# Will this change to a Trainium2 kernel pass its check?

The kernel runs 3 model parts in a row (nomic, lumina, bloom560) on the 8 cores of one Trainium2 chip. It is written with Tile and Bass and kept as a source tree under src/, which a build step joins into one file. The check builds it, runs it in the instruction-level simulator with the race detector on, and compares the outputs with a reference. The source before the change passes.

## The change

~~~diff
--- a/src/common/attention.py
+++ b/src/common/attention.py
@@ -22,7 +22,7 @@
         self.env, self.pre, self.nt, self.nr, self.heads, self.roles, self.mix, self.group = env, pre, nt, nr, heads, roles, mix, group
         self.kv, self.qn = env.sb(pre + "kv"), env.sb(pre + "qn")
         self.kT, self.qT, self.qA = (env.sb("att." + n)[:, :, 0:w] for n, w in (("kT", nr * P), ("qT", nt * P), ("qA", nt * P)))
-        self.pt, self.pv = {}, None
+        self.pt, self.pv, self.s, self.top = {}, None, None, {}
         env.nc.gpsimd.memset(self.kv[:, :, :, E:A], 1.0)
     def flip(self, out, source, i, n, height, engine):
         t = self.env.ps(self.roles["tr0"], [height, n, self.heads, P], BF, self.pre + "tr")
@@ -40,13 +40,22 @@
         for j in range(self.nt):
             pe.transpose(self.env, t[:, j, :], self.qn[:, j, h, :])
         pe.copy(self.env, "dve", self.qA[0:A, h, :], t[:].rearrange("a n p -> a (n p)"))
-    def row_max(self, h, t, role):
-        env, r = self.env, self.nr * P
-        s = env.ps(self.roles[role], [P, r], F32, self.pre + "s")
-        for j in range(0, r, 512):
-            n = min(512, r - j)
-            env.nc.tensor.matmul(s[:, j : j + n], lhsT=self.qT[:, h, t * P : (t + 1) * P], rhs=self.kT[:, h, j : j + n], start=True, stop=True)
-        env.nc.vector.reduce_max(out=self.qn[:, t, h, E:A], in_=s[:], axis=AX.X, negate=True)
+    def row_max(self, h, t, part, role):
+        env, r, tops = self.env, self.nr * P, self.tops(h)
+        if part == 0:
+            self.s = env.ps(self.roles[role], [P, -(-r // 512), 512], F32, self.pre + "s")
+        lo, hi = ((0, 512), (512, r))[part]
+        for j in range(lo, hi, 512):
+            n, rhs = min(512, r - j), self.kT[:, h, j : min(j + 512, r)]
+            env.nc.tensor.matmul(self.s[:, j // 512, 0:n], lhsT=self.qT[:, h, t * P : (t + 1) * P], rhs=rhs, start=True, stop=True)
+        flat = self.s[:].rearrange("p a b -> p (a b)")
+        env.nc.vector.reduce_max(out=tops[:, t, part : part + 1], in_=flat[:, lo:hi], axis=AX.X, negate=True)
+        if t == self.nt - 1 and part == 1:
+            env.nc.vector.tensor_tensor(out=self.qn[:, :, h, E:A], in0=tops[:, :, 0:1], in1=tops[:, :, 1:2], op=ALU.min)
+    def tops(self, h):
+        if h not in self.top:
+            self.top[h] = columns(self.env)[:, 0 : 2 * self.nt].rearrange("p (t a) -> p t a", a=2)
+        return self.top[h]
     def weights(self, h, r):
         env, n = self.env, self.nt * P // 2
         self.pt[h, r] = pt = env.arena.next(self.pre + "PT")
@@ -72,22 +81,25 @@
             out = self.mix[:, a * n : (a + 1) * n, h * E : (h + 1) * E]
             v.tensor_tensor(out=out, in0=sums[:, a, :, 0:E], in1=inv[:, a].unsqueeze(2).to_broadcast([P, n, E]), op=ALU.mult)
     def run(self, beside=lambda h, r: None):
-        for t in range(self.nt):
-            self.row_max(0, t, "s0")
+        parts = [(t, part) for t in range(self.nt) for part in range(2)]
+        for t, part in parts:
+            self.row_max(0, t, part, "s0")
         self.flip_shifted(0)
         steps = [(h, r) for h in range(self.heads) for r in range(self.nr)]
         for i in range(len(steps) + LAG):
             if i < len(steps):
                 h, r = steps[i]
                 if r == 0:
-                    tops = [(self.row_max, h + 1, t, "s") for t in range(self.nt)] if h + 1 < self.heads else []
+                    todo = [(self.row_max, h + 1, t, part, "s") for t, part in parts] if h + 1 < self.heads else []
                 self.weights(h, r)
-                spread(tops, self.nr - r - 2)
+                spread(todo, 2 * (self.nr - r) - 2)
                 beside(h, r)
             if i >= LAG:
                 self.values(*steps[i - LAG])
                 if steps[i - LAG][1] == self.nr - 1:
                     self.divide(steps[i - LAG][0])
-            if i < len(steps) and r == self.nr - 1 and h + 1 < self.heads:
-                self.flip_shifted(h + 1)
+            if i < len(steps):
+                spread(todo, 2 * (self.nr - r) - 3)
+                if r == self.nr - 1 and h + 1 < self.heads:
+                    self.flip_shifted(h + 1)
 
--- a/src/common/exchange.py
+++ b/src/common/exchange.py
@@ -2,15 +2,15 @@
 class Exchange:
     def __init__(self, env):
         self.env, self.tc = env, env.tc
-    def _send(self, moves, how):
-        with self.tc.collective(replica_groups=EVERYONE, shared_outs=[d for d, _, _ in moves], sems=1) as cc:
+    def _send(self, moves, how, stream):
+        with self.tc.collective(replica_groups=EVERYONE, shared_outs=[d for d, _, _ in moves], sems=1, stream=stream) as cc:
             (sem,) = cc.sems
             total = 0
             for dst, src, pattern in moves:
                 total += cc.remote_dma_broadcast_einops(dst, src, remote_sem=sem, **{how: pattern})
             cc.wait_inc(sem, total, acquire=[d for d, _, _ in moves])
-    def gather(self, *moves):
-        self._send(moves, "repeat")
-    def scatter(self, *moves):
-        self._send(moves, "rearrange")
+    def gather(self, *moves, stream=None):
+        self._send(moves, "repeat", stream)
+    def scatter(self, *moves, stream=None):
+        self._send(moves, "rearrange", stream)
 
--- a/src/common/order.py
+++ b/src/common/order.py
@@ -1,5 +1,5 @@
 def spread(calls, steps):
-    n = -(-len(calls) // (steps + 1)) if steps >= 0 else len(calls)
+    n = -(-len(calls) // (steps + 1)) if steps > 0 else len(calls)
     for _ in range(n):
         f, *args = calls.pop(0)
         f(*args)
--- a/src/lumina/mix.py
+++ b/src/lumina/mix.py
@@ -13,7 +13,7 @@
             pe.transpose(env, t[:, i, :], mix[:, i, lo:hi])
         pe.copy(env, "act" if a else "dve", s[0:n, :, a, :], t[:])
     env.exchange.scatter((env.sb("l.recv")[:], s[:], "R p S a c -> S p a R c"))
-def project(env):
+def project(env, beside):
     nc, r, wide = env.nc, env.sb("l.recv"), env.sb("l.wide")
     y = env.ps(plan.PROJ, [P, 3, 512], F32, "l.proj")
     for i in range(4):
@@ -33,6 +33,7 @@
     norms.inverse_std(env, c[:, 26:27], c[:, 25:26], c[:, 27:28], EPS)
     nc.scalar.copy(t[:], x1[:])
     norms.affine(env, h[:], t[:], c[:, 24:25], c[:, 26:27], wide[:, 2, :], wide[:, 1, :])
+    beside()
     for i in range(2):
         ps = env.ps(plan.ROWT, [P, KC // 2, P], BF, "l.rowt")
         for k in range(KC // 2):
--- a/src/lumina/modulate.py
+++ b/src/lumina/modulate.py
@@ -1,7 +1,7 @@
 from src.common import pe
 from src.common.types import ACT, ALU, BF, F32, P
 from src.lumina import plan
-from src.lumina.config import KC
+from src.lumina.config import KC, MODS
 def start(env):
     nc, rows = env.nc, env.sb("l.rows")
     nc.gpsimd.dma_start(out=rows[:, 0, :], in_=env.ins["lumina_cond"].rearrange("o (k p) -> (o k) p", p=P))
@@ -30,19 +30,20 @@
             env.stream.done(f"l.wmod{k // 2}")
     mod = env.sb("l.mod")
     nc.vector.tensor_tensor(out=mod[:], in0=ps[:], in1=bias, op=ALU.add)
-    env.exchange.gather((env.sb("l.modall")[:], mod[:], "R p b -> S p R b"))
+    env.exchange.gather((env.sb("l.modall")[:], mod[:], "R p b -> S p R b"), stream="mod")
 def column(env, m):
     return env.sb("l.modall")[:].rearrange("p r b -> p (r b)")[:, m * KC : (m + 1) * KC]
-def widen(env, m):
-    nc, wide, ident = env.nc, env.sb("l.wide"), env.consts.ident[:].unsqueeze(1).to_broadcast([P, 4, P])
-    for j in range(0, KC, 4):
-        d = env.arena.next("l.diag")
-        nc.vector.tensor_tensor(out=d[:], in0=ident, in1=column(env, m)[:, j : j + 4].unsqueeze(2).to_broadcast([P, 4, P]), op=ALU.mult)
-        ps = env.ps(plan.WIDE, [P, 4 * P], F32, "l.widen")
-        nc.tensor.matmul(ps[:], lhsT=env.consts.ones[:], rhs=d[:].rearrange("p a b -> p (a b)"), start=True, stop=True)
-        out = wide[:, m - 2, j * P : (j + 4) * P]
-        if m == 4:
-            nc.vector.tensor_scalar(out=out, in0=ps[:], scalar1=1.0, scalar2=None, op0=ALU.add)
-        else:
-            pe.copy(env, "act", out, ps[:])
+def widen(env):
+    nc, f, rows = env.nc, env.sb("l.modf"), env.sb("l.modrows")
+    nc.gpsimd.tensor_copy(f[:], env.sb("l.modall")[:].rearrange("p r b -> p (r b)"))
+    four = f[:, 4 * KC : 5 * KC]
+    nc.gpsimd.tensor_scalar(out=four, in0=four, scalar1=1.0, scalar2=None, op0=ALU.add)
+    ps = env.ps(plan.WIDE, [MODS * KC, P], F32, "l.widen")
+    nc.tensor.transpose(ps[:], f[:], env.sb("l.identf")[:])
+    pe.copy(env, "act", rows[:], ps[:])
+    dram = nc.dram_tensor("l_mods", [MODS * KC, P], BF)
+    nc.gpsimd.dma_start(out=dram[:, :], in_=rows[:])
+    flat = dram[:, :].rearrange("(m c) p -> m (c p)", m=MODS)
+    for m in range(2, MODS):
+        nc.gpsimd.dma_start(out=env.sb("l.wide")[:, m - 2, :], in_=flat[m, :].partition_broadcast(P))
 
--- a/src/lumina/plan.py
+++ b/src/lumina/plan.py
@@ -3,8 +3,8 @@
 from src.common.stages import L_ATT, L_FFN, L_MIX, L_OUT, L_QKV, N_FFN, N_LOAD, N_MIX, N_OUT
 from src.common.stream import Load
 from src.common.types import BF, F32, P
-from src.lumina.config import BLOCK, D, HEADS, HIDDEN, KC, KZ, NR, NT
-COND, MOD, BIAS, WIDE = (7, 1, 1), (0, 1, 1), (4, 2, 1), (6, 1, 2)
+from src.lumina.config import BLOCK, D, HEADS, HIDDEN, KC, KZ, MODS, NR, NT
+COND, MOD, BIAS, WIDE, WARM = (7, 1, 1), (0, 1, 1), (4, 2, 1), (6, 1, 1), (5, 1, 1)
 QKV, TR0 = (0, 2, 2), (6, 1, 2)
 ATT = {"s0": (0, 2, 3), "s": (0, 2, 1), "st": (2, 2, 2), "pv": (6, 2, 1), "tr": (0, 1, 1), "tr0": TR0}
 MIXT = (6, 1, 2)
@@ -17,9 +17,11 @@
         Buffer("l.rows", [KC, 2, P], BF, N_LOAD, N_MIX),
         Buffer("l.mod", [P, 9], F32, N_LOAD, N_MIX),
         Buffer("l.modall", [P, 8, 9], F32, N_LOAD, L_QKV),
+        Buffer("l.identf", [P, P], F32, N_MIX, N_FFN),
         Buffer("l.mod0", [P, KC], BF, N_FFN, L_QKV),
-        Buffer("l.diag", [P, 4, P], BF, N_FFN, N_FFN, copies=2),
-        Buffer("l.wide", [P, 4, D], BF, N_FFN, L_OUT),
+        Buffer("l.modrows", [MODS * KC, P], BF, N_FFN, N_FFN),
+        Buffer("l.modf", [P, MODS * KC], F32, N_MIX, N_FFN),
+        Buffer("l.wide", [P, 4, D], BF, L_QKV, L_OUT),
         Buffer("l.wf", [P, KZ, w], BF, N_FFN, L_QKV),
         Buffer("l.brow", [1, w], BF, N_FFN, L_QKV),
         Buffer("l.fold", [P, w], BF, N_FFN, N_FFN, copies=2),
@@ -30,7 +32,7 @@
         Buffer("l.z", [P, 8, KZ, P], BF, N_OUT, L_QKV),
         Buffer("l.raw", [P, 2, 2, HEADS, 64], BF, L_QKV, L_QKV, copies=2),
         Buffer("l.sq", [P, 2, 2, HEADS, 64], BF, L_QKV, L_QKV, copies=2),
-        Buffer("l.rope", [P, 2, HEADS, 64], BF, L_QKV, L_QKV, copies=4),
+        Buffer("l.rope", [P, 4, HEADS, 64], BF, L_QKV, L_QKV, copies=2),
         Buffer("l.mix", [P, NT, HEADS * 64], BF, L_ATT, L_MIX),
         Buffer("l.send", [P, 8, 2, P], BF, L_ATT, L_MIX),
         Buffer("l.recv", [P, 2, 8, P], BF, L_ATT, L_MIX),
--- a/src/lumina/qkv.py
+++ b/src/lumina/qkv.py
@@ -23,13 +23,15 @@
     v.tensor_scalar(out=var, in0=var, scalar1=1.0 / 64, scalar2=EPS, op0=ALU.mult, op1=ALU.add)
     rsqrt(env, var, rstd, tmp)
     return rstd
-def turn(env, att, i, j, raw, rstd):
-    v, x = env.nc.vector, raw[:, j]
+def turn(env, att, i, raw, rstd):
+    v, x = env.nc.vector, raw.rearrange("p i a h e -> p (i a) h e")
     a, b = (env.arena.next("l.rope")[:] for _ in range(2))
-    rope.turn(v, x, x, env.sb("l.cc")[:, i + j], env.sb("l.ss")[:, i + j], a, b)
-    for which, out in enumerate((att.kv[:, i + j, 0:HEADS, 0:64], att.qn[:, i + j, :, 0:64])):
-        at = (2 * j + which) * HEADS
-        v.tensor_tensor(out=out, in0=x[:, which], in1=rstd[:, at : at + HEADS].unsqueeze(2).to_broadcast([P, HEADS, 64]), op=ALU.mult)
+    cc, ss = (env.sb(n)[:, i : i + GROUP].rearrange("p i a e -> p (i a) e") for n in ("l.cc", "l.ss"))
+    rope.turn(v, x, x, cc, ss, a, b)
+    scale = rstd.rearrange("p (i a h) -> p i a h", i=GROUP, a=2)
+    for which, out in enumerate((att.kv[:, i : i + GROUP, 0:HEADS, 0:64], att.qn[:, i : i + GROUP, :, 0:64])):
+        by = scale[:, :, which].unsqueeze(3).to_broadcast([P, GROUP, HEADS, 64])
+        v.tensor_tensor(out=out, in0=raw[:, :, which], in1=by, op=ALU.mult)
 def run(env, att):
     for i in range(0, NR + GROUP, GROUP):
         if i < NR:
@@ -37,9 +39,8 @@
             for j in range(GROUP):
                 project(env, att, i + j, raw[:, j], sq[:, j])
             rstd = scales(env, raw[:], sq[:])
-            for j in range(GROUP):
-                turn(env, att, i, j, raw[:], rstd)
+            turn(env, att, i, raw[:], rstd)
         if i:
-            att.flip_queries(i - GROUP, GROUP)
+            att.flip_queries(i - GROUP, GROUP, "act")
             att.flip_keys(i - GROUP, GROUP)
 
--- a/src/schedule.py
+++ b/src/schedule.py
@@ -1,5 +1,6 @@
 from contextlib import ExitStack
 from concourse import mybir
+from concourse.masks import make_identity
 from src.bloom560 import attend as battend
 from src.bloom560 import cache
 from src.bloom560 import ffn as bffn
@@ -47,6 +48,7 @@
         modulate.start(env)
         nload.start_rows(env)
         fold.tables_start(env)
+        make_identity(env.nc, env.sb("l.identf")[:])
         loads = lplan.early_loads(ins) + nplan.loads(ins) + lplan.loads(ins, bplan.cache_loads(ins)) + bplan.loads(ins) + lplan.last_load()
         env.stream = Stream(env, loads, "ring")
         env.stream.pump()
@@ -56,21 +58,28 @@
             bloom(env)
 def nomic(env, att):
     pe.warm(env, nplan.WARM, 12, "n.warm")
+    nqkv.run(env, att)
     modulate.condition(env)
-    nqkv.run(env, att)
     att.run()
     nmix.send(env)
     modulate.own_part(env)
     fold.tables(env)
-    nmix.project(env, lambda: fold.bias(env))
+    pe.warm(env, nplan.WARM, 12, "n.warm")
+    nmix.project(env, lambda: beside_norm(env))
     for b in range(nffn.BLOCKS):
         nffn.up(env, b)
         beside_nomic(env, b)
     rows.main_norm(env, nffn.down(env), env.sb("n.hm")[:], env.sb("n.ym")[:], 2)
     nfinish.hand_over(env, lconfig.EPS, env.sb("l.z"))
+    env.stream.hold("l.wo0", env.sb("l.z"))
     for q in range(4):
         nffn.up_extra(env, q)
-    rows.extra_norm(env, nffn.down_extra(env)[:], env.sb("n.hx")[:], env.sb("n.yx")[:], 2)
+    y = nffn.down_extra(env)
+    pe.warm(env, nplan.WARM, 14, "n.warm")
+    rows.extra_norm(env, y[:], env.sb("n.hx")[:], env.sb("n.yx")[:], 2)
+def beside_norm(env):
+    fold.bias(env)
+    pe.warm(env, nplan.WARM, 6, "n.warm")
 def beside_nomic(env, b):
     if b == 0:
         nmix.project_extra(env)
@@ -79,15 +88,17 @@
     if 1 <= b <= 3:
         fold.weights(env, 2 * b - 2)
         fold.weights(env, 2 * b - 1)
-    if b > 3:
-        modulate.widen(env, b - 2)
+    if b == 4:
+        modulate.widen(env)
 def lumina(env):
     att = attention.Attention(env, "l.", lconfig.NT, lconfig.NR, lconfig.HEADS, lplan.ATT, env.sb("l.mix"), 4)
     lqkv.run(env, att)
     nfinish.store(env)
     att.run()
     lmix.send(env)
-    lmix.project(env)
+    env.stream.hold("b.k", env.sb("l.recv"))
+    pe.warm(env, lplan.WARM, 18, "l.warm")
+    lmix.project(env, lambda: pe.warm(env, lplan.WARM, 26, "l.warm"))
     cache.start(env)
     lfinish.finish(env, lffn.run(env, lambda b: beside_lumina(env, b)))
     bqkv.send_tokens(env, env.sb("l.y"))
~~~

## Review

The diff moves modulate.condition after nqkv.run in nomic() and adds make_identity, two hold calls and several warm calls in src/schedule.py. What does the order of calls around those hunks look like before the change, and which stage names or arenas are opened there?

~~~text
$ cat -n src/schedule.py | sed -n '24,100p'
24	from src.nomic import finish as nfinish
25	from src.nomic import load as nload
26	from src.nomic import mix as nmix
27	from src.nomic import plan as nplan
28	from src.nomic import qkv as nqkv
29	from src.nomic import rows
30	from src.nomic.config import HEADS, NR, NT
31	LIMIT = 206 * 1024
32	BY_HAND = {mybir.EngineType.PE, mybir.EngineType.DVE, mybir.EngineType.Activation}
33	RING = 112 * 1024
34	def run(env):
35	    with ExitStack() as stack:
36	        buffers = consts.buffers(LAST) + small.buffers(LAST) + segments.buffers(LAST) + attention.shared(HEADS, nconfig.ROWS, lconfig.ROWS, L_ATT) + [Buffer("ring", [P, RING // 2], BF, 0, LAST)]
37	        buffers += nplan.buffers() + lplan.buffers(LAST) + bplan.buffers()
38	        env.arena = Arena(stack, env.tc, buffers, LIMIT)
39	        env.pid = env.nc.partition_id()
40	        env.consts = Consts(env)
41	        attention.clear(env)
42	        env.exchange = Exchange(env)
43	        ins = env.ins
44	        att = attention.Attention(env, "n.", NT, NR, HEADS, nplan.ATT, env.sb("n.mix"), NT)
45	        nload.start(env)
46	        segments.start(env)
47	        modulate.start(env)
48	        nload.start_rows(env)
49	        fold.tables_start(env)
50	        loads = lplan.early_loads(ins) + nplan.loads(ins) + lplan.loads(ins, bplan.cache_loads(ins)) + bplan.loads(ins) + lplan.last_load()
51	        env.stream = Stream(env, loads, "ring")
52	        env.stream.pump()
53	        with env.tc.manual_schedule(engines=BY_HAND):
54	            nomic(env, att)
55	            lumina(env)
56	            bloom(env)
57	def nomic(env, att):
58	    pe.warm(env, nplan.WARM, 12, "n.warm")
59	    modulate.condition(env)
60	    nqkv.run(env, att)
61	    att.run()
62	    nmix.send(env)
63	    modulate.own_part(env)
64	    fold.tables(env)
65	    nmix.project(env, lambda: fold.bias(env))
66	    for b in range(nffn.BLOCKS):
67	        nffn.up(env, b)
68	        beside_nomic(env, b)
69	    rows.main_norm(env, nffn.down(env), env.sb("n.hm")[:], env.sb("n.ym")[:], 2)
70	    nfinish.hand_over(env, lconfig.EPS, env.sb("l.z"))
71	    for q in range(4):
72	        nffn.up_extra(env, q)
73	    rows.extra_norm(env, nffn.down_extra(env)[:], env.sb("n.hx")[:], env.sb("n.yx")[:], 2)
74	def beside_nomic(env, b):
75	    if b == 0:
76	        nmix.project_extra(env)
77	    elif b == 2:
78	        nmix.flip_extra(env)
79	    if 1 <= b <= 3:
80	        fold.weights(env, 2 * b - 2)
81	        fold.weights(env, 2 * b - 1)
82	    if b > 3:
83	        modulate.widen(env, b - 2)
84	def lumina(env):
85	    att = attention.Attention(env, "l.", lconfig.NT, lconfig.NR, lconfig.HEADS, lplan.ATT, env.sb("l.mix"), 4)
86	    lqkv.run(env, att)
87	    nfinish.store(env)
88	    att.run()
89	    lmix.send(env)
90	    lmix.project(env)
91	    cache.start(env)
92	    lfinish.finish(env, lffn.run(env, lambda b: beside_lumina(env, b)))
93	    bqkv.send_tokens(env, env.sb("l.y"))
94	    lfinish.store(env)
95	def beside_lumina(env, b):
96	    if b == 2:
97	        cache.tables(env)
98	    for i in range(3 * (b - 3), min(3 * (b - 2), 16)):
99	        if i >= 0:
100	            cache.flip_keys(env, i)
~~~

Lines 57-83 show that widen runs inside the FFN loop; the diff writes l.identf right after line 49, before the manual schedule of line 53. The plan hunk starts l.wide only at L_QKV and l.identf at N_MIX. How does Arena, built on line 38, place a Buffer from its stages, and does it open tiles by stage or by first use?

~~~text
$ cat -n src/common/arena.py | sed -n '1,70p'
1	import random
2	from bisect import insort
3	from src.common.types import BANK, size_of
4	ALIGN = 64
5	class Buffer:
6	    def __init__(self, name, shape, dtype, first, last, copies=1):
7	        self.name, self.shape, self.dtype, self.first, self.last, self.copies = name, list(shape), dtype, first, last, copies
8	        self.size = -(-size_of(shape, dtype) // ALIGN) * ALIGN
9	        self.offset = None
10	    @property
11	    def total(self):
12	        return self.size * self.copies
13	    def overlaps(self, other):
14	        return self.first <= other.last and other.first <= self.last
15	def first_fit(order):
16	    placed, top = [], 0
17	    for b in order:
18	        at = 0
19	        for start, p in placed:
20	            if p.overlaps(b):
21	                if at + b.total <= start:
22	                    break
23	                at = max(at, start + p.total)
24	        insort(placed, (at, b), key=lambda x: x[0])
25	        top = max(top, at + b.total)
26	    return top, placed
27	def pack(buffers, limit, tries=300):
28	    rng, best = random.Random(1), None
29	    for i in range(tries):
30	        order = sorted(buffers, key=lambda b: -b.total * (rng.uniform(0.3, 1) if i else 1))
31	        best = min(best or (1 << 30, None), first_fit(order), key=lambda x: x[0])
32	        if best[0] <= limit:
33	            break
34	    assert best[0] <= limit, f"SBUF plan needs {best[0]} bytes of {limit}"
35	    for at, b in best[1]:
36	        b.offset = at
37	    return best[0]
38	class Arena:
39	    def __init__(self, stack, tc, buffers, limit):
40	        self.used = pack(buffers, limit)
41	        self.plan = {b.name: b for b in buffers}
42	        assert len(self.plan) == len(buffers), "two buffers have one name"
43	        self.sbuf = stack.enter_context(tc.sbuf_pool(name="arena", bufs=1))
44	        self.psum = stack.enter_context(tc.psum_pool(name="banks", bufs=1))
45	        self.turn, self.kept, self.serial = {}, {}, 0
46	    def fresh(self, name, copy=0, shape=None, dtype=None):
47	        b = self.plan[name]
48	        self.serial += 1
49	        return self.sbuf.tile(shape or b.shape, dtype or b.dtype, name=f"{name.replace('.', '_')}_{self.serial}", offset=b.offset + copy * b.size)
50	    def one(self, name, copy=0):
51	        if (name, copy) not in self.kept:
52	            self.kept[name, copy] = self.fresh(name, copy)
53	        return self.kept[name, copy]
54	    def next(self, name):
55	        i = self.turn.get(name, 0)
56	        self.turn[name] = (i + 1) % self.plan[name].copies
57	        return self.fresh(name, i)
58	    def bytes_at(self, name, offset, shape, dtype):
59	        b = self.plan[name]
60	        assert offset + size_of(shape, dtype) <= b.total, (name, offset, shape)
61	        self.serial += 1
62	        return self.sbuf.tile(shape, dtype, name=f"{name.replace('.', '_')}_{self.serial}", offset=b.offset + offset)
63	    def bank(self, role, shape, dtype, tag):
64	        first, banks, tiles = role
65	        i = self.turn.get(role, 0)
66	        self.turn[role] = (i + 1) % tiles
67	        assert size_of(shape, dtype) <= banks * BANK, (tag, shape)
68	        self.serial += 1
69	        return self.psum.tile(shape, dtype, name=f"{tag.replace('.', '_')}_{self.serial}", offset=(first + i * banks) * BANK)
~~~

Line 14 decides sharing by stage intervals alone, line 50 creates tiles at first use at a fixed offset, so a tile used outside its interval may land on live bytes. Hazard A: l.wide written before L_QKV. Hazard B: l.identf written before N_MIX. Which stage numbers hold, and which buffers of every plan are live around those stages?

~~~text
$ grep -rnE 'Buffer\(|^(N_|L_|B_)|^KEEP|LAST\b.*=|BLOCKS =|^[A-Z_, ]+ = (range|[0-9])' src
src/bloom560/config.py:1:B, D, PAST, HEADS, HIDDEN, EPS = 16, 1024, 512, 2, 512, 1e-5
src/bloom560/config.py:5:G_A, B_A, B_O, G_M, B_M, B_DOWN, B_Q, B_K, B_V, B_UP, VECS = 0, 8, 16, 24, 32, 40, 48, 49, 50, 51, 55
src/bloom560/plan.py:12:        Buffer("b.k", [P, B, HEADS, C, 64], BF, L_MIX, B_ATT),
src/bloom560/plan.py:13:        Buffer("b.v", [P, B, HEADS, C, 64], BF, L_MIX, B_ATT),
src/bloom560/plan.py:14:        Buffer("b.rows", [VECS, P], BF, L_MIX, L_FFN),
src/bloom560/plan.py:15:        Buffer("b.vec", [P, VECS], F32, L_FFN, B_OUT),
src/bloom560/plan.py:16:        Buffer("b.slope", [ROWS, 1], BF, L_MIX, L_FFN),
src/bloom560/plan.py:17:        Buffer("b.alibi", [ROWS, PAST], F32, L_FFN, B_ATT),
src/bloom560/plan.py:18:        Buffer("b.sel", [ROWS, P], BF, L_FFN, B_ATT),
src/bloom560/plan.py:19:        Buffer("b.stack", [ROWS, B], BF, L_FFN, B_ATT),
src/bloom560/plan.py:20:        Buffer("b.qz", [P, B, ROWS], BF, L_FFN, B_ATT),
src/bloom560/plan.py:21:        Buffer("b.pz", [P, ROWS], BF, L_FFN, B_ATT),
src/bloom560/plan.py:22:        Buffer("b.x0", wide, BF, L_OUT, L_OUT),
src/bloom560/plan.py:23:        Buffer("b.xall", [P, 8, KC * B], BF, L_OUT, B_MIX),
src/bloom560/plan.py:24:        Buffer("b.f32", wide, F32, B_QKV, B_OUT, copies=6),
src/bloom560/plan.py:25:        Buffer("b.x1", wide, F32, B_MIX, B_OUT),
src/bloom560/plan.py:26:        Buffer("b.sq", wide, BF, B_QKV, B_FFN, copies=2),
src/bloom560/plan.py:27:        Buffer("b.h", wide, BF, B_QKV, B_FFN),
src/bloom560/plan.py:28:        Buffer("b.qkv", [P, 3, B], F32, B_QKV, B_ATT),
src/bloom560/plan.py:29:        Buffer("b.s", [ROWS, PAST + 1], F32, B_ATT, B_ATT, copies=2),
src/bloom560/plan.py:30:        Buffer("b.p", [ROWS, PAST + 1], BF, B_ATT, B_ATT),
src/bloom560/plan.py:31:        Buffer("b.pT", [P, C, ROWS], BF, B_ATT, B_ATT),
src/bloom560/plan.py:32:        Buffer("b.d", [ROWS, B], BF, B_ATT, B_ATT),
src/bloom560/plan.py:33:        Buffer("b.mix", [P, B], BF, B_ATT, B_MIX),
src/bloom560/plan.py:34:        Buffer("b.mixall", [P, 8, B], BF, L_OUT, B_MIX),
src/bloom560/plan.py:35:        Buffer("b.hid", [P, HIDDEN // P, B], BF, B_FFN, B_FFN),
src/bloom560/plan.py:36:        Buffer("b.part", wide, F32, B_FFN, B_OUT),
src/bloom560/plan.py:37:        Buffer("b.parts", [P, 8, KC * B], F32, L_OUT, B_OUT),
src/bloom560/plan.py:38:        Buffer("b.y", wide, BF, B_OUT, B_OUT),
src/bloom560/plan.py:39:        Buffer("b.out", [B, KC, P], BF, B_OUT, B_OUT),
src/bloom560/ffn.py:7:CUBE, ROOT = 0.044715, 0.7978845608028654
src/schedule.py:31:LIMIT = 206 * 1024
src/schedule.py:33:RING = 112 * 1024
src/schedule.py:36:        buffers = consts.buffers(LAST) + small.buffers(LAST) + segments.buffers(LAST) + attention.shared(HEADS, nconfig.ROWS, lconfig.ROWS, L_ATT) + [Buffer("ring", [P, RING // 2], BF, 0, LAST)]
src/common/stages.py:1:N_LOAD, N_QKV, N_ATT, N_MIX, N_FFN, N_OUT, L_QKV, L_ATT, L_MIX, L_FFN, L_OUT, B_QKV, B_ATT, B_MIX, B_FFN, B_OUT = range(16)
src/common/stages.py:2:LAST = B_OUT
src/common/arena.py:4:ALIGN = 64
src/common/stream.py:2:LANES = 10
src/common/small.py:3:WIDTH = 48
src/common/small.py:5:    return [Buffer("c.small", [P, WIDTH], F32, 0, last, copies=12)]
(127 lines in all)
~~~

The output was cut at 40 of 127 lines, so the Lumina and Nomic plans did not show; src/common/stages.py line 1 orders N_LOAD, N_QKV, N_ATT, N_MIX, N_FFN, N_OUT, L_QKV. The diff edits src/lumina/plan.py, so which Lumina buffers share stages with l.identf, l.modf and l.wide?

~~~text
$ cat -n src/lumina/plan.py | sed -n '1,80p'
1	from src.common import attention
2	from src.common.arena import Buffer
3	from src.common.stages import L_ATT, L_FFN, L_MIX, L_OUT, L_QKV, N_FFN, N_LOAD, N_MIX, N_OUT
4	from src.common.stream import Load
5	from src.common.types import BF, F32, P
6	from src.lumina.config import BLOCK, D, HEADS, HIDDEN, KC, KZ, NR, NT
7	COND, MOD, BIAS, WIDE = (7, 1, 1), (0, 1, 1), (4, 2, 1), (6, 1, 2)
8	QKV, TR0 = (0, 2, 2), (6, 1, 2)
9	ATT = {"s0": (0, 2, 3), "s": (0, 2, 1), "st": (2, 2, 2), "pv": (6, 2, 1), "tr": (0, 1, 1), "tr0": TR0}
10	MIXT = (6, 1, 2)
11	PROJ, ROWT = (0, 3, 1), (3, 1, 2)
12	GATE, UP, HIDT, DOWN = (0, 1, 2), (2, 1, 2), (4, 1, 1), (5, 3, 1)
13	def buffers(last):
14	    w = 3 * HEADS * 64
15	    return attention.buffers("l.", NT, NR, HEADS, L_QKV, L_ATT) + [
16	        Buffer("l.cond", [P, 64], BF, N_LOAD, N_MIX),
17	        Buffer("l.rows", [KC, 2, P], BF, N_LOAD, N_MIX),
18	        Buffer("l.mod", [P, 9], F32, N_LOAD, N_MIX),
19	        Buffer("l.modall", [P, 8, 9], F32, N_LOAD, L_QKV),
20	        Buffer("l.mod0", [P, KC], BF, N_FFN, L_QKV),
21	        Buffer("l.diag", [P, 4, P], BF, N_FFN, N_FFN, copies=2),
22	        Buffer("l.wide", [P, 4, D], BF, N_FFN, L_OUT),
23	        Buffer("l.wf", [P, KZ, w], BF, N_FFN, L_QKV),
24	        Buffer("l.brow", [1, w], BF, N_FFN, L_QKV),
25	        Buffer("l.fold", [P, w], BF, N_FFN, N_FFN, copies=2),
26	        Buffer("l.angles", [P, 2, NR, 32], BF, N_LOAD, N_FFN),
27	        Buffer("l.gains", [P, 2, 64], BF, N_LOAD, N_FFN),
28	        Buffer("l.cc", [P, NR, 2, 64], BF, N_FFN, L_QKV),
29	        Buffer("l.ss", [P, NR, 2, 64], BF, N_FFN, L_QKV),
30	        Buffer("l.z", [P, 8, KZ, P], BF, N_OUT, L_QKV),
31	        Buffer("l.raw", [P, 2, 2, HEADS, 64], BF, L_QKV, L_QKV, copies=2),
32	        Buffer("l.sq", [P, 2, 2, HEADS, 64], BF, L_QKV, L_QKV, copies=2),
33	        Buffer("l.rope", [P, 2, HEADS, 64], BF, L_QKV, L_QKV, copies=4),
34	        Buffer("l.mix", [P, NT, HEADS * 64], BF, L_ATT, L_MIX),
35	        Buffer("l.send", [P, 8, 2, P], BF, L_ATT, L_MIX),
36	        Buffer("l.recv", [P, 2, 8, P], BF, L_ATT, L_MIX),
37	        Buffer("l.x1", [P, D], F32, L_MIX, L_OUT),
38	        Buffer("l.h", [P, D], BF, L_MIX, L_MIX),
39	        Buffer("l.ln", [P, D], F32, L_MIX, L_OUT),
40	        Buffer("l.hT", [P, KC, P], BF, L_MIX, L_FFN),
41	        Buffer("l.hid", [P, BLOCK], BF, L_FFN, L_FFN, copies=2),
42	        Buffer("l.hidT", [P, HIDDEN // P, P], BF, L_FFN, L_FFN),
43	        Buffer("l.th", [P, BLOCK], BF, L_FFN, L_FFN, copies=2),
44	        Buffer("l.tmp", [P, BLOCK], F32, L_FFN, L_FFN, copies=2),
45	        Buffer("l.y", [P, D], BF, L_OUT, last),
46	    ]
47	def chunks(w, row, n):
48	    return w[row : row + n * P, :].rearrange("(k p) c -> p k c", p=P)
49	def early_loads(ins):
50	    mod = ins["lumina_w_mod"]
51	    out = [Load(f"l.wmod{i}", [P, 2, 9 * P], BF, [(lambda t: t[:], chunks(mod, 2 * i * P, 2))]) for i in range(KC // 2)]
52	    parts = []
53	    for i, n in enumerate(("k", "q", "v")):
54	        parts.append((lambda t, i=i: t[:, :, i * 192 : (i + 1) * 192], chunks(ins["lumina_w_" + n], 0, KC)))
55	    return out + [Load("l.wqkv", [P, KC, 3 * HEADS * 64], BF, parts)]
56	def loads(ins, between):
57	    wo = ins["lumina_w_o"].rearrange("(r q) c -> q r c", q=HEADS * 64)
58	    out = []
59	    for i in range(4):
60	        two = slice(2 * i, 2 * i + 2)
61	        out.append(Load(f"l.wo{i}", [P, 2, 2, D], BF, [(lambda t: t[:, 0], wo[0:P, two]), (lambda t: t[0:64, 1], wo[P:, two])]))
62	    n = HIDDEN // BLOCK
63	    for b in range(n + 1):
64	        if b < n:
65	            cols = slice(b * BLOCK, (b + 1) * BLOCK)
66	            out += [Load(f"l.{w}{b}", [P, KC, BLOCK], BF, [(lambda t: t[:], chunks(ins["lumina_w_" + w], 0, KC)[:, :, cols])]) for w in ("gate", "up")]
67	        if b > 0:
68	            out += between if b == 2 else []
69	            out.append(Load(f"l.down{b - 1}", [P, 4, D], BF, [(lambda t: t[:], chunks(ins["lumina_w_down"], (b - 1) * BLOCK, 4))]))
70	    return out
71	def last_load():
72	    return [Load("l.all", [P, 8, D], BF, [])]
~~~

src/common/stages.py line 1 ranks N_LOAD below N_MIX and N_FFN below L_QKV. Which Nomic buffers, listed in the plan that src/schedule.py line 37 adds, live in stages before N_MIX and in N_FFN or N_OUT, and so may be placed on the bytes of l.identf, l.modf or l.wide?

~~~text
$ grep -rnE 'Buffer\(|import|^[A-Z]' src/nomic/plan.py
1:from src.common import attention, segments
2:from src.common.arena import Buffer
3:from src.common.stages import L_MIX, L_QKV, N_ATT, N_FFN, N_LOAD, N_MIX, N_OUT, N_QKV
4:from src.common.stream import Load
5:from src.common.types import BF, F32, P
6:from src.nomic.config import BLOCK, D, EXTRA, GROUPS, HEADS, HIDDEN, KC, MAIN, NR, NT, ROWS
7:QKV, XT, TR0, WARM = (0, 2, 2), (4, 1, 2), (6, 1, 2), (7, 1, 1)
8:ATT = {"s0": (0, 3, 2), "s": (0, 3, 1), "st": (3, 2, 2), "pv": (7, 1, 1), "tr": (0, 1, 1), "tr0": TR0}
9:MIXT = (5, 1, 2)
10:PROJ_MAIN, PROJ_EXTRA, ROWT, SHARE = (0, 2, 1), (7, 1, 1), (2, 1, 1), (6, 1, 1)
11:GATE, UP, DOWN_MAIN = (0, 1, 2), (2, 1, 2), (4, 2, 1)
12:ZT = (6, 1, 1)
13:X_GATE, X_UP, X_DOWN = (0, 1, 2), (2, 1, 2), (4, 1, 1)
14:WO_PAD = 1536
18:        Buffer("n.xin", [P, NR, D], BF, N_LOAD, N_QKV),
19:        Buffer("n.xT", [P, KC, ROWS], BF, N_LOAD, N_QKV),
20:        Buffer("n.xmain", [P, D], BF, N_LOAD, N_MIX),
21:        Buffer("n.xextra", seg, BF, N_LOAD, N_FFN),
22:        Buffer("n.cc", [P, NR, 64], BF, N_LOAD, N_QKV),
23:        Buffer("n.ss", [P, NR, 64], BF, N_LOAD, N_QKV),
24:        Buffer("n.rope", [P, HEADS, 64], BF, N_QKV, N_QKV, copies=4),
25:        Buffer("n.wqkv", [P, KC, 3 * HEADS * 64], BF, N_LOAD, N_QKV),
26:        Buffer("n.mix", [P, NT, HEADS * 64], BF, N_ATT, N_MIX),
27:        Buffer("n.sendm", [P, 8, 2, 64], BF, N_ATT, N_MIX),
28:        Buffer("n.sendx", [P, 8, 2, 16], BF, N_ATT, N_MIX),
29:        Buffer("n.recvm", [P, 2, 8, 64], BF, N_LOAD, N_MIX),
30:        Buffer("n.recvx", [P, 2, 8, 16], BF, N_LOAD, N_FFN),
31:        Buffer("n.vec", [P, 4, D], BF, N_LOAD, N_OUT),
32:        Buffer("n.vecx", [seg[0], 4, seg[1]], BF, N_LOAD, L_QKV),
33:        Buffer("n.hm", [P, D], BF, N_MIX, N_OUT),
34:        Buffer("n.hx", seg, BF, N_FFN, L_QKV),
35:        Buffer("n.ln", [P, D], F32, N_MIX, N_OUT),
36:        Buffer("n.lnx", seg, F32, N_FFN, L_QKV),
37:        Buffer("n.hT", [P, KC, MAIN], BF, N_MIX, N_FFN),
38:        Buffer("n.hxT", [P, KC, EXTRA], BF, N_FFN, L_QKV),
39:        Buffer("n.hid", [P, HIDDEN // P, MAIN], BF, N_FFN, N_FFN),
40:        Buffer("n.hidx", [P, HIDDEN // P, EXTRA], BF, N_OUT, L_QKV),
41:        Buffer("n.th", [P, 3, MAIN], BF, N_FFN, L_QKV, copies=2),
42:        Buffer("n.tmp", [P, 3, MAIN], F32, N_FFN, L_QKV, copies=2),
43:        Buffer("n.ym", [P, D], BF, N_OUT, L_MIX),
(43 lines in all)
~~~

Lumina lines 16-46 and Nomic lines 18-43 showed many buffers outside N_MIX to N_FFN, among them n.xin, n.xT and n.rope, that may share bytes with l.identf; n.hid and n.hT may share with l.wide. The fold calls stand beside modulate in src/schedule.py lines 49 and 64: which tiles and engines do they use, in what order?

~~~text
$ cat -n src/lumina/fold.py | sed -n '1,65p'
1	from src.common import pe
2	from src.common.types import ALU, F32, P
3	from src.lumina import plan
4	from src.lumina.config import HEADS, KC, KZ, NR
5	from src.lumina.modulate import column
6	KQ, W = 2 * HEADS * 64, 3 * HEADS * 64
7	def tables_start(env):
8	    nc, ang, g = env.nc, env.sb("l.angles"), env.sb("l.gains")
9	    for i, name in enumerate(("cos", "sin")):
10	        for h in range(2):
11	            src = env.ins["lumina_" + name][512 * h : 512 * (h + 1), :].rearrange("(r j) c -> j r c", j=64)
12	            nc.gpsimd.dma_start(out=ang[64 * h : 64 * (h + 1), i], in_=src)
13	    for i, name in enumerate(("g_kn", "g_qn")):
14	        nc.gpsimd.dma_start(out=g[:, i, :], in_=env.ins["lumina_" + name][:].partition_broadcast(P))
15	def tables(env):
16	    v, ang, g, cc, ss = env.nc.vector, env.sb("l.angles"), env.sb("l.gains"), env.sb("l.cc"), env.sb("l.ss")
17	    for i in range(2):
18	        even, odd = (g[:, i, s::2].unsqueeze(1).to_broadcast([P, NR, 32]) for s in range(2))
19	        v.tensor_tensor(out=cc[:, :, i, 0:32], in0=ang[:, 0], in1=even, op=ALU.mult)
20	        v.tensor_tensor(out=cc[:, :, i, 32:64], in0=ang[:, 0], in1=odd, op=ALU.mult)
21	        v.scalar_tensor_tensor(out=ss[:, :, i, 0:32], in0=ang[:, 1], scalar=-1.0, in1=odd, op0=ALU.mult, op1=ALU.mult)
22	        v.tensor_tensor(out=ss[:, :, i, 32:64], in0=ang[:, 1], in1=even, op=ALU.mult)
23	def parity(x, s):
24	    return x.rearrange("p (h i s) -> p s h i", s=2, i=32)[:, s]
25	def half(x, s):
26	    return x.rearrange("p (h s i) -> p s h i", s=2, i=32)[:, s]
27	def bias(env):
28	    nc, w, row, mod0, scale = env.nc, env.stream.take("l.wqkv"), env.sb("l.brow"), env.sb("l.mod0"), column(env, 1)
29	    nc.gpsimd.tensor_copy(mod0[:], column(env, 0))
30	    nc.gpsimd.tensor_scalar(out=scale, in0=scale, scalar1=1.0, scalar2=None, op0=ALU.add)
31	    ps = env.ps(plan.BIAS, [1, 2, 512], F32, "l.bias")
32	    for j, (lo, hi) in enumerate(((0, KQ), (KQ, W))):
33	        pe.accumulate(env, ps[:, j, 0 : hi - lo], [(mod0[:, k : k + 1], w[:, k, lo:hi]) for k in range(KC)])
34	    for s in range(2):
35	        pe.copy(env, "act", half(row[:, 0:KQ], s), parity(ps[:, 0, 0:KQ], s))
36	    pe.copy(env, "act", row[:, KQ:W], ps[:, 1, 0 : W - KQ])
37	def weights(env, c):
38	    v, w, wf, scale, t = env.nc.vector, env.stream.take("l.wqkv"), env.sb("l.wf"), column(env, 1), env.arena.next("l.fold")
39	    v.tensor_scalar(out=t[:], in0=w[:, c, :], scalar1=scale[:, c : c + 1], scalar2=None, op0=ALU.mult)
40	    other = scale[:, KZ + c : KZ + c + 1]
41	    for s in range(2):
42	        out, x, y = half(wf[:, c, 0:KQ], s), parity(w[:, KZ + c, 0:KQ], s), parity(t[:, 0:KQ], s)
43	        v.scalar_tensor_tensor(out=out, in0=x, scalar=other, in1=y, op0=ALU.mult, op1=ALU.add)
44	    v.scalar_tensor_tensor(out=wf[:, c, KQ:W], in0=w[:, KZ + c, KQ:W], scalar=other, in1=t[:, KQ:W], op0=ALU.mult, op1=ALU.add)
45	    if c == KZ - 1:
46	        env.stream.done("l.wqkv")
~~~

fold.tables on nc.vector, called before nmix.project, writes l.cc and l.ss, declared only from N_FFN; fold.bias writes l.brow and l.mod0, also declared from N_FFN. Hazard C: the repacked plan may place them on bytes that N_MIX tiles still need on that engine. Which remaining buffers and size constants enter the pack of src/schedule.py lines 36-37?

~~~text
$ grep -rnE 'Buffer\((pre|f"|name|"[ac-kmo-z])|^(A|B|C|D|E|P|BANK|ROWS|MAIN|EXTRA|NT|NR|KC|KZ|MODS|BLOCK|HEADS|HIDDEN|GROUPS|LAG|SEG|TOKENS)\b[A-Z0-9_, ]* = |def size_of|prod|seg = |wide = |attention\.buffers|segments\.buffers|return \[Buffer' src
src/bloom560/config.py:1:B, D, PAST, HEADS, HIDDEN, EPS = 16, 1024, 512, 2, 512, 1e-5
src/bloom560/config.py:2:KC = D // 128
src/bloom560/config.py:3:C = PAST // 128
src/bloom560/config.py:4:ROWS = B * HEADS
src/bloom560/plan.py:10:    wide = [P, KC, B]
src/bloom560/attend.py:33:    wide = env.ps(plan.WIDE, [P, B], F32, "b.wide")
src/schedule.py:36:        buffers = consts.buffers(LAST) + small.buffers(LAST) + segments.buffers(LAST) + attention.shared(HEADS, nconfig.ROWS, lconfig.ROWS, L_ATT) + [Buffer("ring", [P, RING // 2], BF, 0, LAST)]
src/common/small.py:5:    return [Buffer("c.small", [P, WIDTH], F32, 0, last, copies=12)]
src/common/consts.py:5:    return [Buffer("c.ident", [P, P], BF, 0, last), Buffer("c.ones", [P, P], BF, 0, last), Buffer("c.wide", [P, 512], BF, 0, last)]
src/common/consts.py:9:        self.ident, self.ones, self.wide = env.sb("c.ident"), env.sb("c.ones"), env.sb("c.wide")
src/common/rope.py:10:    wide = [x.shape[0], x.shape[1], x.shape[2], 64]
src/common/attention.py:6:E = 64
src/common/attention.py:7:A = E + 1
src/common/attention.py:8:LAG = 2
src/common/attention.py:10:    return [Buffer(f"att.{n}", [P, heads, w], BF, 0, last) for n, w in (("kT", keys), ("qT", queries), ("qA", queries))]
src/common/attention.py:16:        Buffer(pre + "kv", [P, nr, 2 * heads, A], BF, first, last),
src/common/attention.py:17:        Buffer(pre + "qn", [P, nt, heads, A], BF, first, last),
src/common/attention.py:18:        Buffer(pre + "PT", [P, nt * P], BF, last, last, copies=4),
src/common/types.py:2:P = 128
src/common/types.py:9:BANK = 2048
src/common/types.py:11:def size_of(shape, dtype):
src/common/segments.py:3:ROWS, PARTS = 32, 3
src/common/segments.py:6:    return [Buffer("c.share", [HEIGHT, HEIGHT], F32, 0, last)]
src/common/segments.py:14:def product(env, out, pairs, width):
src/nomic/mix.py:35:    segments.product(env, y[:], pairs(env.sb("n.recvx"), wo, slice(0, None)), 256)
src/nomic/config.py:1:ROWS, D, HIDDEN, EPS = 1280, 768, 3072, 1e-5
src/nomic/config.py:2:HEADS, GROUPS = 3, 4
src/nomic/config.py:3:MAIN, EXTRA = 128, 32
src/nomic/config.py:4:NT, NR = 5, 10
src/nomic/config.py:5:KC = D // 128
src/nomic/config.py:6:BLOCK = 384
src/nomic/plan.py:16:    seg = [segments.HEIGHT, D // segments.PARTS]
src/nomic/plan.py:17:    return attention.buffers("n.", NT, NR, HEADS, N_QKV, N_ATT) + [
src/nomic/ffn.py:38:    segments.product(env, y[:], [(hid[:, k, :], w[k // 4][:, k % 4, :]) for k in range(n)], 256)
src/lumina/mix.py:17:    nc, r, wide = env.nc, env.sb("l.recv"), env.sb("l.wide")
src/lumina/config.py:1:ROWS, D, HIDDEN, EPS = 1024, 1536, 4096, 1e-6
src/lumina/config.py:2:HEADS = 3
src/lumina/config.py:3:NT, NR = 8, 8
src/lumina/config.py:4:KC, KZ = 12, 6
src/lumina/config.py:5:BLOCK = 512
(42 lines in all)
~~~

Sizes from the printed shapes place c.small, n.recvm and n.xmain first-fit; n.xmain, declared 0 to 3, seems to land where l.cc and l.ss, 4 to 6, are placed. Three matches past line 43 of the Nomic plan, listed as 43 in all, were cut off. Which buffers are they, and could they change this?

~~~text
$ cat -n src/nomic/plan.py | sed -n '15,60p'
15	def buffers():
16	    seg = [segments.HEIGHT, D // segments.PARTS]
17	    return attention.buffers("n.", NT, NR, HEADS, N_QKV, N_ATT) + [
18	        Buffer("n.xin", [P, NR, D], BF, N_LOAD, N_QKV),
19	        Buffer("n.xT", [P, KC, ROWS], BF, N_LOAD, N_QKV),
20	        Buffer("n.xmain", [P, D], BF, N_LOAD, N_MIX),
21	        Buffer("n.xextra", seg, BF, N_LOAD, N_FFN),
22	        Buffer("n.cc", [P, NR, 64], BF, N_LOAD, N_QKV),
23	        Buffer("n.ss", [P, NR, 64], BF, N_LOAD, N_QKV),
24	        Buffer("n.rope", [P, HEADS, 64], BF, N_QKV, N_QKV, copies=4),
25	        Buffer("n.wqkv", [P, KC, 3 * HEADS * 64], BF, N_LOAD, N_QKV),
26	        Buffer("n.mix", [P, NT, HEADS * 64], BF, N_ATT, N_MIX),
27	        Buffer("n.sendm", [P, 8, 2, 64], BF, N_ATT, N_MIX),
28	        Buffer("n.sendx", [P, 8, 2, 16], BF, N_ATT, N_MIX),
29	        Buffer("n.recvm", [P, 2, 8, 64], BF, N_LOAD, N_MIX),
30	        Buffer("n.recvx", [P, 2, 8, 16], BF, N_LOAD, N_FFN),
31	        Buffer("n.vec", [P, 4, D], BF, N_LOAD, N_OUT),
32	        Buffer("n.vecx", [seg[0], 4, seg[1]], BF, N_LOAD, L_QKV),
33	        Buffer("n.hm", [P, D], BF, N_MIX, N_OUT),
34	        Buffer("n.hx", seg, BF, N_FFN, L_QKV),
35	        Buffer("n.ln", [P, D], F32, N_MIX, N_OUT),
36	        Buffer("n.lnx", seg, F32, N_FFN, L_QKV),
37	        Buffer("n.hT", [P, KC, MAIN], BF, N_MIX, N_FFN),
38	        Buffer("n.hxT", [P, KC, EXTRA], BF, N_FFN, L_QKV),
39	        Buffer("n.hid", [P, HIDDEN // P, MAIN], BF, N_FFN, N_FFN),
40	        Buffer("n.hidx", [P, HIDDEN // P, EXTRA], BF, N_OUT, L_QKV),
41	        Buffer("n.th", [P, 3, MAIN], BF, N_FFN, L_QKV, copies=2),
42	        Buffer("n.tmp", [P, 3, MAIN], F32, N_FFN, L_QKV, copies=2),
43	        Buffer("n.ym", [P, D], BF, N_OUT, L_MIX),
44	        Buffer("n.yx", seg, BF, L_QKV, L_QKV),
45	        Buffer("n.z", [P, D], BF, N_OUT, N_OUT),
46	        Buffer("n.zT", [P, KC, P], BF, N_OUT, N_OUT),
47	    ]
48	def chunks(w, row, n):
49	    return w[row : row + n * P, :].rearrange("(k p) c -> p k c", p=P)
50	def loads(ins):
51	    wo = ins["nomic_w_o"].rearrange("(g r) c -> r g c", r=HEADS * 64)
52	    out = [Load("n.wo", [P, 2 * GROUPS, D], BF, [(lambda t: t[:, 0:GROUPS, :], wo[0:P]), (lambda t: t[0:64, GROUPS:, :], wo[P:])], pad=WO_PAD)]
53	    for b in range(HIDDEN // BLOCK):
54	        parts = []
55	        for i, w in enumerate(("nomic_w_gate", "nomic_w_up")):
56	            parts.append((lambda t, i=i: t[:, i], chunks(ins[w], 0, KC)[:, :, b * BLOCK : (b + 1) * BLOCK]))
57	        out.append(Load(f"n.gu{b}", [P, 2, KC, BLOCK], BF, parts))
58	    for b in range(HIDDEN // 512):
59	        out.append(Load(f"n.down{b}", [P, 4, D], BF, [(lambda t: t[:], chunks(ins["nomic_w_down"], b * 512, 4))]))
60	    return out
~~~

src/schedule.py line 64 calls fold.tables, which writes l.cc and l.ss with nc.vector, ahead of nmix.project on line 65. Which file and line reads or writes n.xmain and on which engine, and how do segments.HEIGHT and env.sb read?

~~~text
$ grep -rnE 'n\.xmain|HEIGHT =|def shared|def sb|arena\.one|size \*=|return .*(size|shape|itemsize|numel)|SIZE|manual_schedule|"n\.recvm"|"n\.vec"' src
src/schedule.py:53:        with env.tc.manual_schedule(engines=BY_HAND):
src/common/arena.py:12:        return self.size * self.copies
src/common/arena.py:49:        return self.sbuf.tile(shape or b.shape, dtype or b.dtype, name=f"{name.replace('.', '_')}_{self.serial}", offset=b.offset + copy * b.size)
src/common/arena.py:62:        return self.sbuf.tile(shape, dtype, name=f"{name.replace('.', '_')}_{self.serial}", offset=b.offset + offset)
src/common/arena.py:69:        return self.psum.tile(shape, dtype, name=f"{tag.replace('.', '_')}_{self.serial}", offset=(first + i * banks) * BANK)
src/common/env.py:5:    def sb(self, name):
src/common/env.py:6:        return self.arena.one(name)
src/common/env.py:8:        return self.arena.bank(role, shape, dtype, tag)
src/common/attention.py:9:def shared(heads, keys, queries, last):
src/common/segments.py:4:HEIGHT = ROWS * PARTS
src/nomic/mix.py:17:    env.exchange.scatter((env.sb("n.recvm")[:], sm[:], p), (env.sb("n.recvx")[:], sx[:], p))
src/nomic/mix.py:25:        pe.accumulate(env, y[:, j, 0:384], pairs(env.sb("n.recvm"), wo, slice(j * 384, (j + 1) * 384)))
src/nomic/mix.py:26:    rows.main_norm(env, y, env.sb("n.xmain")[:], hm[:], 0)
src/nomic/rows.py:8:    s, t, vec = env.arena.fresh("n.ln"), columns(env), env.sb("n.vec")
src/nomic/plan.py:20:        Buffer("n.xmain", [P, D], BF, N_LOAD, N_MIX),
src/nomic/plan.py:29:        Buffer("n.recvm", [P, 2, 8, 64], BF, N_LOAD, N_MIX),
src/nomic/plan.py:31:        Buffer("n.vec", [P, 4, D], BF, N_LOAD, N_OUT),
src/nomic/load.py:26:    q, x, xm, xx = env.nc.gpsimd, env.ins["nomic_x"], env.sb("n.xmain"), env.sb("n.xextra")
src/nomic/load.py:35:        q.dma_start(out=env.sb("n.vec")[:, i, :], in_=v[:].partition_broadcast(P))
~~~

src/nomic/plan.py lines 43-46 hide no early buffer, and src/nomic/mix.py line 26 uses n.xmain after fold.tables has created l.cc. Arena line 49 passes sbuf.tile an offset. Does Tile make a new tile at an occupied offset wait for the old tile's later users, or does it end the old tile at once?

~~~text
$ grep -rnE 'offset.*(overlap|alias|release|wait|live|tile)|overlap.*(tile|release|wait|alloc)|(release|free).*(last|implicit|auto|scope).*|deadlock|cycle of|cannot be ordered' docs
(library or docs, not printed)
~~~

src/nomic/load.py line 26 names n.xmain and the gpsimd queue, and src/nomic/mix.py line 26 passes it to rows.main_norm in src/nomic/rows.py. Which engine reads n.xmain there, and so what stands behind fold.tables on that engine in the manual order?

~~~text
$ cat -n src/nomic/rows.py | sed -n '1,30p'
1	from src.common import norms, segments
2	from src.common.small import columns
3	from src.common.types import ALU, F32
4	from src.nomic import plan
5	from src.nomic.config import EPS
6	H = segments.HEIGHT
7	def main_norm(env, y, x, out, i):
8	    s, t, vec = env.arena.fresh("n.ln"), columns(env), env.sb("n.vec")
9	    split = lambda v: v.rearrange("p (j c) -> p j c", j=2)
10	    env.nc.vector.tensor_tensor(out=split(s[:]), in0=y[:, :, 0:384], in1=split(x), op=ALU.add)
11	    norms.moments(env, t[:, 24:26], t[:, 0:12], s[:], 384)
12	    norms.inverse_std(env, t[:, 26:27], t[:, 25:26], t[:, 27:28], EPS)
13	    norms.affine(env, out, s[:], t[:, 24:25], t[:, 26:27], vec[:, i, :], vec[:, i + 1, :])
14	def extra_norm(env, y, x, out, i):
15	    s, t, vec = env.arena.fresh("n.lnx"), columns(env)[0:H], env.sb("n.vecx")
16	    env.nc.vector.tensor_tensor(out=s[:], in0=y, in1=x, op=ALU.add)
17	    norms.moments(env, t[:, 24:26], t[:, 0:6], s[:], 256)
18	    segments.share_moments(env, env.ps(plan.SHARE, [H, 2], F32, "n.share")[:], t[:, 24:26], t[:, 28:29])
19	    norms.inverse_std(env, t[:, 26:27], t[:, 25:26], t[:, 27:28], EPS)
20	    norms.affine(env, out, s[:], t[:, 24:25], t[:, 26:27], vec[:, i, :], vec[:, i + 1, :])
~~~

nc.vector reads n.xmain on src/nomic/rows.py line 10, after fold.tables. The grep pointed to docs/trainium-docs/programming-models/02-tile.md lines 48-61, where overlapping offset tiles are allowed and a tile's first write waits for earlier tiles that it overlaps; its end was cut. Does that wait cover accesses later in program order, and what does that give under a manual order?

~~~text
$ cat -n docs/trainium-docs/programming-models/02-tile.md | sed -n '46,64p'
(library or docs, not printed)
~~~

The page says that a first write waits until earlier-written overlapping tiles have had their last use. With first-fit, n.xmain starts at 71936+2048+1024+2048+1984 = 79040 above the ring and is 1536 long; l.ss starts at 77056+2048 = 79104 and is 2048 long. Does the check stop on a wait cycle between fold.tables and main_norm?

## Verdict

1. The change starts l.wide at L_QKV instead of N_FFN, so first-fit (arena.py 15-26) may put n.vec under it, and some later offsets may move.
2. Offsets above the ring, from the printed shapes: qA ends at 71936; n.recvm 71936-73984; l.rope 71936-75008; n.vecx 75008-77056; l.cc 77056-79104; l.ss 79104-81152; n.qn 77056-79040; n.xmain 79040-80576. Stages 0-3 and 4-6 do not meet, so pack accepts n.xmain under l.cc and l.ss. The first, unshuffled try likely fits 96256 and is kept.
3. fold.tables (fold.py 15-22) writes l.cc and l.ss on nc.vector at N_MIX, before nmix.project (schedule.py 64-65). There rows.py line 10 reads n.xmain on nc.vector. DVE order is manual. 02-tile.md line 48 makes the first write wait for the last use of n.xmain, which stands behind it on DVE: a cycle. The old order was the same; the old packing likely kept the bytes apart.
4. l.wide is written at block 4, over n.vec, which main_norm still reads later; those DMAs are outside BY_HAND and likely just wait.
5. l.identf is written at N_LOAD, likely over n.xin; likely a wait.
6. Open and unread: the l_mods DRAM round trip, the collective stream, stream.hold, warm bank reuse. The roles s and tr share bank 0 in both plans, but spread empties the next head's row_max calls before its flip_shifted.
7. Step 3 weighs most: deadlock.

Forecast: deadlock.

## The check

~~~text
tile_stack_nomic_lumina_bloom560.py: 41 modules, 1390 lines
E   concourse.bass_interp.DeadlockException: Deadlock detected!
E   Tile ring_244_1621 (needed by I-4698, InstRemoteWaitInc from src/common/stream.py:40) is waiting for a slot of tag 'offset=24576 bytes=6144 bufs=1 align_bytes=32' of pool 'arena' (bufs=1); live tiles on the bytes of that tag's free slots: ring_29_235.
E   Tile ring_245_1626 (needed by I-4703, InstRemoteWaitInc from src/common/stream.py:40) is waiting for a slot of tag 'offset=30720 bytes=6144 bufs=1 align_bytes=32' of pool 'arena' (bufs=1); live tiles on the bytes of that tag's free slots: ring_29_235.
E   Tile ring_246_1631 (needed by I-4708, InstRemoteWaitInc from src/common/stream.py:40) is waiting for a slot of tag 'offset=36864 bytes=6144 bufs=1 align_bytes=32' of pool 'arena' (bufs=1); live tiles on the bytes of that tag's free slots: ring_29_235, ring_30_242.
E   Tile ring_247_1636 (needed by I-4713, InstRemoteWaitInc from src/common/stream.py:40) is waiting for a slot of tag 'offset=43008 bytes=6144 bufs=1 align_bytes=32' of pool 'arena' (bufs=1); live tiles on the bytes of that tag's free slots: ring_30_242.
E   Tile ring_248_1641 (needed by I-4718, InstRemoteWaitInc from src/common/stream.py:40) is waiting for a slot of tag 'offset=49152 bytes=6144 bufs=1 align_bytes=32' of pool 'arena' (bufs=1); live tiles on the bytes of that tag's free slots: ring_30_242.
E   Tile ring_281_2010 (needed by I-4723, InstRemoteWaitInc from src/common/stream.py:40) is waiting for a slot of tag 'offset=55296 bytes=12288 bufs=1 align_bytes=32' of pool 'arena' (bufs=1); live tiles on the bytes of that tag's free slots: ring_31_248, ring_32_254.
E   Tile ring_286_2060 (needed by I-4728, InstRemoteWaitInc from src/common/stream.py:40) is waiting for a slot of tag 'offset=67584 bytes=12288 bufs=1 align_bytes=32' of pool 'arena' (bufs=1); live tiles on the bytes of that tag's free slots: ring_32_254, ring_33_260.
E   Tile ring_287_2102 (needed by I-4733, InstRemoteWaitInc from src/common/stream.py:40) is waiting for a slot of tag 'offset=79872 bytes=12288 bufs=1 align_bytes=32' of pool 'arena' (bufs=1); live tiles on the bytes of that tag's free slots: ring_33_260, ring_34_266.
E   Tile ring_292_2187 (needed by I-4738, InstRemoteWaitInc from src/common/stream.py:40) is waiting for a slot of tag 'offset=92160 bytes=12288 bufs=1 align_bytes=32' of pool 'arena' (bufs=1); live tiles on the bytes of that tag's free slots: ring_35_272, ring_36_278.
E   Tile b_rows_457_3427 (needed by I-3428, InstDMACopy from src/bloom560/cache.py:12) is waiting for a slot of tag 'offset=206208 bytes=256 bufs=1 align_bytes=32' of pool 'arena' (bufs=1); live tiles on the bytes of that tag's free slots: l_modall_199_1244.
E   Tile b_slope_458_3438 (needed by I-3439, InstDMACopy from src/bloom560/cache.py:17) is waiting for a slot of tag 'offset=206464 bytes=32 bufs=1 align_bytes=32' of pool 'arena' (bufs=1); live tiles on the bytes of that tag's free slots: l_modall_199_1244.
E   Tile ring_297_2272 (needed by I-4743, InstRemoteWaitInc from src/common/stream.py:40) is waiting for a slot of tag 'offset=0 bytes=12288 bufs=1 align_bytes=32' of pool 'arena' (bufs=1); live tiles on the bytes of that tag's free slots: ring_195_1153, ring_196_1195.
E   Tile ring_301_2355 (needed by I-4748, InstRemoteWaitInc from src/common/stream.py:40) is waiting for a slot of tag 'offset=12288 bytes=12288 bufs=1 align_bytes=32' of pool 'arena' (bufs=1); live tiles on the bytes of that tag's free slots: ring_196_1195, ring_197_1237.
E   Tile l_cc_200_1250 (needed by I-1252, InstTensorTensor from src/lumina/fold.py:19) is waiting for a slot of tag 'offset=191744 bytes=2048 bufs=1 align_bytes=32' of pool 'arena' (bufs=1); live tiles on the bytes of that tag's free slots: n_xmain_16_164.
E   If tiles on the same bytes must be live at the same time, give one of them other bytes, for example with offset= or a larger ring window.
Core 0 deadlocked waiting for tile slot ring_244_1621 (space=SB, bytes=786432, tag=Some("offset=24576 bytes=6144 bufs=1 align_bytes=32_arena_95")) in I-4698
Core 0 deadlocked waiting for tile slot ring_245_1626 (space=SB, bytes=786432, tag=Some("offset=30720 bytes=6144 bufs=1 align_bytes=32_arena_95")) in I-4703
Core 0 deadlocked waiting for tile slot ring_246_1631 (space=SB, bytes=786432, tag=Some("offset=36864 bytes=6144 bufs=1 align_bytes=32_arena_95")) in I-4708
Core 0 deadlocked waiting for tile slot ring_247_1636 (space=SB, bytes=786432, tag=Some("offset=43008 bytes=6144 bufs=1 align_bytes=32_arena_95")) in I-4713
Core 0 deadlocked waiting for tile slot ring_248_1641 (space=SB, bytes=786432, tag=Some("offset=49152 bytes=6144 bufs=1 align_bytes=32_arena_95")) in I-4718
Core 0 deadlocked waiting for tile slot ring_281_2010 (space=SB, bytes=1572864, tag=Some("offset=55296 bytes=12288 bufs=1 align_bytes=32_arena_95")) in I-4723
Core 0 deadlocked waiting for tile slot ring_286_2060 (space=SB, bytes=1572864, tag=Some("offset=67584 bytes=12288 bufs=1 align_bytes=32_arena_95")) in I-4728
Core 0 deadlocked waiting for tile slot ring_287_2102 (space=SB, bytes=1572864, tag=Some("offset=79872 bytes=12288 bufs=1 align_bytes=32_arena_95")) in I-4733
Core 0 deadlocked waiting for tile slot ring_292_2187 (space=SB, bytes=1572864, tag=Some("offset=92160 bytes=12288 bufs=1 align_bytes=32_arena_95")) in I-4738
Core 0 deadlocked waiting for tile slot b_rows_457_3427 (space=SB, bytes=32768, tag=Some("offset=206208 bytes=256 bufs=1 align_bytes=32_arena_95")) in I-3428
Core 0 deadlocked waiting for tile slot b_rows_457_3427 (space=SB, bytes=32768, tag=Some("offset=206208 bytes=256 bufs=1 align_bytes=32_arena_95")) in I-3429
Core 0 deadlocked waiting for tile slot b_rows_457_3427 (space=SB, bytes=32768, tag=Some("offset=206208 bytes=256 bufs=1 align_bytes=32_arena_95")) in I-3430
Core 0 deadlocked waiting for tile slot b_rows_457_3427 (space=SB, bytes=32768, tag=Some("offset=206208 bytes=256 bufs=1 align_bytes=32_arena_95")) in I-3431
Core 0 deadlocked waiting for tile slot b_rows_457_3427 (space=SB, bytes=32768, tag=Some("offset=206208 bytes=256 bufs=1 align_bytes=32_arena_95")) in I-3432
Core 0 deadlocked waiting for tile slot b_rows_457_3427 (space=SB, bytes=32768, tag=Some("offset=206208 bytes=256 bufs=1 align_bytes=32_arena_95")) in I-3433
Core 0 deadlocked waiting for tile slot b_rows_457_3427 (space=SB, bytes=32768, tag=Some("offset=206208 bytes=256 bufs=1 align_bytes=32_arena_95")) in I-3434
Core 0 deadlocked waiting for tile slot b_rows_457_3427 (space=SB, bytes=32768, tag=Some("offset=206208 bytes=256 bufs=1 align_bytes=32_arena_95")) in I-3435
Core 0 deadlocked waiting for tile slot b_rows_457_3427 (space=SB, bytes=32768, tag=Some("offset=206208 bytes=256 bufs=1 align_bytes=32_arena_95")) in I-3436
Core 0 deadlocked waiting for tile slot b_rows_457_3427 (space=SB, bytes=32768, tag=Some("offset=206208 bytes=256 bufs=1 align_bytes=32_arena_95")) in I-3437
Core 0 deadlocked waiting for tile slot b
~~~

## Finding the cause

The build stopped with l_cc_200 at offset 191744, fold.py line 19, waiting for n_xmain_16; 191744 less the ring 114688 is 77056, the computed place. fold.bias, which the diff leaves in the project callback, writes l.brow and l.mod0, also declared from N_FFN. Where in src/nomic/mix.py does that callback stand against the n.xmain and n.recvm reads?

~~~text
$ cat -n src/nomic/mix.py | sed -n '1,46p'
1	from src.common import pe, segments
2	from src.common.types import BF, F32, P
3	from src.nomic import plan, rows
4	from src.nomic.config import EXTRA, GROUPS, KC, MAIN, NT
5	def send(env):
6	    mix, sm, sx = env.sb("n.mix"), env.sb("n.sendm"), env.sb("n.sendx")
7	    env.nc.gpsimd.memset(sm[64:P, :, 1, :], 0.0)
8	    env.nc.gpsimd.memset(sx[64:P, :, 1, :], 0.0)
9	    for a, (lo, hi) in enumerate(((0, 128), (128, 192))):
10	        n = hi - lo
11	        t = env.ps(plan.MIXT, [n, NT, P], BF, "n.mixt")
12	        for i in range(NT):
13	            pe.transpose(env, t[:, i, :], mix[:, i, lo:hi])
14	        pe.copy(env, "dve", sm[0:n, :, a, :], t[:, 0:4, :].rearrange("p t (o j) -> p (t o) j", j=64))
15	        pe.copy(env, "act", sx[0:n, :, a, :], t[:, 4, :].rearrange("p (o j) -> p o j", j=16))
16	    p = "R p S a c -> S p a R c"
17	    env.exchange.scatter((env.sb("n.recvm")[:], sm[:], p), (env.sb("n.recvx")[:], sx[:], p))
18	def pairs(recv, wo, cols):
19	    of = lambda a, k, g: recv[0:k, a, 2 * g : 2 * g + 2, :].rearrange("p r c -> p (r c)")
20	    return [(of(a, k, g), wo[0:k, a * GROUPS + g, cols]) for g in range(GROUPS) for a, k in ((0, P), (1, 64))]
21	def project(env, beside):
22	    wo, hm = env.stream.take("n.wo"), env.sb("n.hm")
23	    y = env.ps(plan.PROJ_MAIN, [MAIN, 2, 512], F32, "n.pm")
24	    for j in range(2):
25	        pe.accumulate(env, y[:, j, 0:384], pairs(env.sb("n.recvm"), wo, slice(j * 384, (j + 1) * 384)))
26	    rows.main_norm(env, y, env.sb("n.xmain")[:], hm[:], 0)
27	    beside()
28	    t = env.ps(plan.ROWT, [P, KC, MAIN], BF, "n.rowt")
29	    for k in range(KC):
30	        pe.transpose(env, t[:, k, :], hm[:, k * P : (k + 1) * P])
31	    pe.copy(env, "act", env.sb("n.hT")[:], t[:])
32	def project_extra(env):
33	    wo, hx = env.stream.take("n.wo"), env.sb("n.hx")
34	    y = env.ps(plan.PROJ_EXTRA, [segments.HEIGHT, 256], F32, "n.px")
35	    segments.product(env, y[:], pairs(env.sb("n.recvx"), wo, slice(0, None)), 256)
36	    env.stream.done("n.wo")
37	    rows.extra_norm(env, y[:], env.sb("n.xextra")[:], hx[:], 0)
38	def flip_extra(env):
39	    hx = env.sb("n.hx")
40	    t = env.ps(plan.SHARE, [P, 2, segments.HEIGHT], BF, "n.rowx")
41	    for b in range(2):
42	        pe.transpose(env, t[:, b, :], hx[:, b * P : (b + 1) * P])
43	    out = env.sb("n.hxT")[:].rearrange("p (j b) r -> p b j r", b=2)
44	    pe.copy(env, "dve", out, t[:].rearrange("p b (j r) -> p b j r", r=EXTRA))
~~~

src/nomic/mix.py line 27 calls the callback after main_norm on line 26, so the DVE reads of n.xmain and the PE reads of n.recvm precede fold.bias, while fold.tables runs before project. Does the kernel build and match the reference once l.cc and l.ss are declared from N_MIX, the stage of their first write?

The build names l_cc_200, needed by src/lumina/fold.py line 19, waiting for bytes that n_xmain_16 still holds. src/lumina/plan.py declares l.cc and l.ss from N_FFN, but fold.tables writes them at N_MIX, before nmix.project. main_norm (src/nomic/mix.py line 26, src/nomic/rows.py line 10) reads n.xmain on DVE afterwards, and DVE is ordered by hand, so the write waits for a read queued behind it. The late declaration was there before; the diff set it off by starting l.wide at L_QKV, so first-fit moves n.vec under l.wide and then puts l.cc at 77056-79104, l.ss at 79104-81152 and n.xmain at 79040-80576 above the ring. The ring and Bloom tiles listed likely wait on the stalled work.

~~~diff
--- a/src/lumina/plan.py
+++ b/src/lumina/plan.py
@@ -27,8 +27,8 @@
         Buffer("l.fold", [P, w], BF, N_FFN, N_FFN, copies=2),
         Buffer("l.angles", [P, 2, NR, 32], BF, N_LOAD, N_FFN),
         Buffer("l.gains", [P, 2, 64], BF, N_LOAD, N_FFN),
-        Buffer("l.cc", [P, NR, 2, 64], BF, N_FFN, L_QKV),
-        Buffer("l.ss", [P, NR, 2, 64], BF, N_FFN, L_QKV),
+        Buffer("l.cc", [P, NR, 2, 64], BF, N_MIX, L_QKV),
+        Buffer("l.ss", [P, NR, 2, 64], BF, N_MIX, L_QKV),
         Buffer("l.z", [P, 8, KZ, P], BF, N_OUT, L_QKV),
         Buffer("l.raw", [P, 2, 2, HEADS, 64], BF, L_QKV, L_QKV, copies=2),
         Buffer("l.sq", [P, 2, 2, HEADS, 64], BF, L_QKV, L_QKV, copies=2),
~~~

The build should finish: n.xmain is pushed above l.ss, to 81152-82688 above the ring, and the total stays under the limit. The run likely passes; the DRAM round trip of l_mods, the collective stream and the early l.wide write remain unread risks.

~~~text
tile_stack_nomic_lumina_bloom560.py: 41 modules, 1390 lines
Relative error of output 0 in the simulator: 3.608e-03
Relative error of output 1 in the simulator: 4.286e-03
Relative error of output 2 in the simulator: 5.674e-03
1 passed
~~~

## Why

The build stopped in Tile's scheduler: l_cc_200, needed by src/lumina/fold.py line 19, waited for bytes on which n_xmain_16 was live. fold.tables writes l.cc on nc.vector before nmix.project, where src/nomic/rows.py line 10 reads n.xmain on the same engine; DVE is in BY_HAND, so the write waited for a read behind it. src/lumina/plan.py declared l.cc from N_FFN, and n.xmain ends at N_MIX, so the packer could let them share bytes. With l.cc and l.ss declared from N_MIX the check passed. The runs do not isolate which buffer edit moved the offsets; the later start of l.wide is likely. Here the declaration from N_FFN passed before the change and failed once l.cc lay on n.xmain, while the declaration from N_MIX, the stage of the first write, held.

Read before the verdict: src/schedule.py:24-100, src/common/arena.py:1-70, src/lumina/plan.py:1-80, src/lumina/fold.py:1-65, src/nomic/plan.py:15-60, src/nomic/rows.py:1-30, docs/trainium-docs/programming-models/02-tile.md:46-64.
